# Will this change to a Trainium2 kernel pass its check?

The kernel runs 3 model parts in a row (vitl, musicgen, llama1b) on the 8 cores of one Trainium2 chip. It is written with Tile and Bass and kept as a source tree under src/, which a build step joins into one file. The check builds it, runs it in the instruction-level simulator with the race detector on, and compares the outputs with a reference. The source before the change passes.

## The change

~~~diff
--- a/src/schedule.py
+++ b/src/schedule.py
@@ -89,10 +89,9 @@
     fold.products(k, "vitl_fold", [vitl_mlp.products(v)], 3)
     consts.fill(k, 4, 2, v.wo[:, 0:512])
     vitl_attn.divide(k, v, 1)
-    vitl_attn.turn(k, v, 1, (0,))
     own[0].sums()
     k.stream.some(3, "load_w1", behind=[first.recv[1]], depth=3)
-    vitl_attn.turn(k, v, 1, (1,))
+    vitl_attn.turn(k, v, 1)
     own[0].scales()
     fold.biases(k, "vitl_fold_out", [vitl_mlp.products(v)], 3)
     vitl_mlp.prepare(k, v)
@@ -125,9 +124,9 @@
     out[0].open()
     mg_prepare.source_flip(k, m)
     mg_prepare.scale(k, m, "wk", "g_a", range(4))
-    mg_prepare.source(k, m)
     consts.fill(k, 3, 3, v.wo[:, 0:512])
     out[0].sums()
+    mg_prepare.source(k, m)
     k.stream.some(4, "load_w2", behind=[first.recv[1]], depth=3)
     consts.fill(k, 2, 3, v.wo[:, 0:512])
     out[0].scales()
@@ -195,8 +194,8 @@
     x.scatter_half(first)
     mg_attn.peaks(k, m, 1)
     cross[0].open()
+    cross[0].sums()
     fold.products(k, "mg_fold_m", mg_prepare.products(m, "mlp"), 3)
-    cross[0].sums()
     k.stream.some(4, "load_w4", behind=[first.recv[1]], depth=3)
     cross[0].scales()
     fold.biases(k, "mg_fold_m_out", mg_prepare.products(m, "mlp"), 3)
~~~

## Review

The change moves one turn part, one source and one sums in src/schedule.py. What stands before and after the first two places in lines 80 to 159?

~~~text
$ cat -n src/schedule.py | sed -n '80,159p'
80	    consts.fill(k, 8, 4, v.wk[:, 0:4, :])
81	    vitl_attn.divide(k, v, 0)
82	    vitl_attn.turn(k, v, 0)
83	    vitl_attn.weigh(k, v, 0)
84	    vitl_attn.project(k, v, 0)
85	    x.scatter_half(first)
86	    vitl_attn.peaks(k, v, 1)
87	    own[0].open()
88	    k.gains.spread(3)
89	    fold.products(k, "vitl_fold", [vitl_mlp.products(v)], 3)
90	    consts.fill(k, 4, 2, v.wo[:, 0:512])
91	    vitl_attn.divide(k, v, 1)
92	    vitl_attn.turn(k, v, 1, (0,))
93	    own[0].sums()
94	    k.stream.some(3, "load_w1", behind=[first.recv[1]], depth=3)
95	    vitl_attn.turn(k, v, 1, (1,))
96	    own[0].scales()
97	    fold.biases(k, "vitl_fold_out", [vitl_mlp.products(v)], 3)
98	    vitl_mlp.prepare(k, v)
99	    vitl_attn.weigh(k, v, 1)
100	    own[0].normalize()
101	    own[0].leave()
102	    x.normed(first)
103	    vitl_attn.project(k, v, 1)
104	    x.scatter_half(second)
105	    own[0].low()
106	    vitl_mlp.scale(k, v)
107	    consts.preload(k, F.Sigmoid)
108	    fold.products(k, "mg_fold", mg_prepare.products(m, "attn"), 3)
109	    fold.biases(k, "mg_fold_out", mg_prepare.products(m, "attn"), 3)
110	    own[1].open()
111	    consts.fill(k, 8, 2, v.wo[:, 0:512])
112	    vitl_mlp.up(k, v, 0)
113	    k.stream.some(7, "load_c2", behind=[first.hT])
114	    own[1].sums()
115	    vitl_mlp.down(k, v, 0, (0,))
116	    mg_prepare.scale(k, m, "wq", "g_a", range(4))
117	    vitl_mlp.down(k, v, 0, (1,))
118	    x.scatter_half(first)
119	    own[1].scales()
120	    own[1].normalize()
121	    own[1].leave()
122	    x.normed(second)
123	    mg_prepare.scale(k, m, "wq", "g_a", range(4, 8))
124	    own[1].low()
125	    out[0].open()
126	    mg_prepare.source_flip(k, m)
127	    mg_prepare.scale(k, m, "wk", "g_a", range(4))
128	    mg_prepare.source(k, m)
129	    consts.fill(k, 3, 3, v.wo[:, 0:512])
130	    out[0].sums()
131	    k.stream.some(4, "load_w2", behind=[first.recv[1]], depth=3)
132	    consts.fill(k, 2, 3, v.wo[:, 0:512])
133	    out[0].scales()
134	    consts.fill(k, 2, 3, v.wo[:, 0:512])
135	    out[0].normalize()
136	    out[0].leave()
137	    x.normed(first)
138	    mg_prepare.scale(k, m, "wk", "g_a", range(4, 8))
139	    vitl_mlp.up(k, v, 1)
140	    fold.products(k, "mg_fold_c", mg_prepare.products(m, "cross"), 3)
141	    mg_prepare.scale(k, m, "wv", "g_a")
142	    fold.biases(k, "mg_fold_c_out", mg_prepare.products(m, "cross"), 3)
143	    consts.preload(k, F.Exp)
144	    consts.fill(k, 3, 3, v.wo[:, 0:512])
145	    return out[1]
146	def musicgen(k, v, m, l, merging, out):
147	    x, (first, second) = k.x, k.half
148	    own = [mg_own.attention(k, h, v.y[h]) for h in (0, 1)]
149	    cross = [mg_own.cross(k, h) for h in (0, 1)]
150	    result = mg_own.result(k, 0)
151	    mg_attn.heads(k, m, 0)
152	    k.stream.some(7, "load_c3", behind=[first.hT])
153	    k.pool_after(first.hT)
154	    seen = x.gather_rows(6, v.y[0], first.rows, 24, hold=True)
155	    mg_attn.peaks(k, m, 0)
156	    vitl_mlp.down_pe(k, v, 1, (0,))
157	    mg_attn.divide(k, m, 0)
158	    mg_attn.turn(k, m, 0)
159	    vitl_mlp.down_out(k, v, 1, (0,))
~~~

Lines 80 to 159 show two of the places: turn for half 1 at 92 and 95, source at 128 before fill and sums. The change itself shows the third, products before sums. Where are turn, source, source_flip, products, biases, sums, open, scales and some defined?

~~~text
$ grep -rnE 'def (turn|source|source_flip|products|biases|sums|open|scales|some|fill|divide|prepare)\b|^class ' src
src/vitl/mlp.py:6:def products(p):
src/vitl/mlp.py:8:def prepare(k, p):
src/vitl/attn.py:9:def divide(k, p, h, tiles=BOTH):
src/vitl/attn.py:11:def turn(k, p, h, tiles=BOTH):
src/vitl/plan.py:5:class Plan:
src/vitl/enter.py:14:def scales(k, p):
src/musicgen/cross.py:18:def divide(k, p, h, tiles=BOTH):
src/musicgen/cross.py:20:def turn(k, p, h, tiles=BOTH):
src/musicgen/attn.py:15:def divide(k, p, h, tiles=BOTH):
src/musicgen/attn.py:17:def turn(k, p, h, tiles=BOTH):
src/musicgen/plan.py:3:class Plan:
src/musicgen/prepare.py:4:def source_flip(k, p):
src/musicgen/prepare.py:14:def source(k, p):
src/musicgen/prepare.py:25:def products(p, name):
src/common/mix.py:3:def turn(k, name, w, values, tiles=(0, 1)):
src/common/mix.py:63:def products(k, s, w, t, pairs):
src/common/norm.py:2:class Moments:
src/common/owner.py:5:class Own:
src/common/owner.py:11:    def open(self):
src/common/owner.py:20:    def sums(self):
src/common/owner.py:42:    def scales(self):
src/common/arena.py:39:class Arena:
src/common/work.py:3:class Half:
src/common/core.py:6:class Count:
src/common/core.py:13:class Section:
src/common/core.py:34:class Core:
src/common/banks.py:2:class Banks:
src/common/stream.py:4:class Stream:
src/common/stream.py:13:    def some(self, n, name, behind=(), depth=DEPTH):
src/common/consts.py:4:class Consts:
src/common/consts.py:87:def fill(k, n, bank, rows=None):
src/common/vectors.py:3:class Gains:
src/common/vectors.py:32:class Columns:
src/common/fold.py:2:def products(k, name, parts, bank):
src/common/fold.py:13:def biases(k, name, parts, bank):
src/common/exchange.py:3:class Exchange:
src/common/softmax.py:32:def divide(k, name, w, keys, tiles=(0, 1)):
src/build.py:43:class Module:
src/llama1b/merge.py:22:class Merging:
src/llama1b/merge.py:26:    def some(self, n, half):
(41 lines in all)
~~~

The grep gives src/common/owner.py line 20 for sums, src/common/mix.py line 3 for turn and src/musicgen/prepare.py line 14 for source. What do the Own methods read, write and wait for?

~~~text
$ cat -n src/common/owner.py | sed -n '1,80p'
1	from src.common.ops import A, F, QUAD, quarter
2	COLS = slice(0, 256)
3	def both(k, w):
4	    return [(k.consts.ident[:], w.top[:]), (k.consts.ident[:], w.low[:])]
5	class Own:
6	    def __init__(self, k, name, w, parts, out, norm=True):
7	        self.k, self.name, self.w, self.parts, self.out, self.norm = k, name, w, parts, out, norm
8	        self.bank, self.side = (k.banks.of(w.h, 0, i) for i in (0, 1))
9	    def section(self, step):
10	        return self.k.section(f"{self.name}_{step}")
11	    def open(self):
12	        k, c = self.k, self.k.consts
13	        with self.section("open") as s:
14	            for i, (lhsT, rows) in enumerate(self.parts):
15	                ins = k.nc.tensor.matmul(self.bank[:, COLS], lhsT=lhsT, rhs=rows, start=i == 0, stop=False)
16	            if self.norm:
17	                ins = k.nc.tensor.matmul(self.side[:, 0:2], lhsT=c.unit[:], rhs=c.eps[:, 0:2], start=True, stop=False)
18	            s.pe(ins)
19	            s.until(s.pe, self.bank, *k.tensors_of(*(x for pair in self.parts for x in pair)), *([self.side, c.unit, c.eps] if self.norm else []))
20	    def sums(self):
21	        k, nc, w, m, bank = self.k, self.k.nc, self.w, self.w.moments, self.bank
22	        with self.section("sums") as s:
23	            for t in (0, 1):
24	                for q in range(4):
25	                    ins = nc.tensor.matmul(bank[QUAD * q : QUAD * q + QUAD, COLS], lhsT=k.consts.sel[:, t, :], rhs=w.recv[t][:, quarter(q)],
26	                                           start=False, stop=t == 1)
27	            free = s.pe.sem, s.pe(ins)
28	            if self.norm:
29	                dve = s.dve
30	                nc.vector.wait_ge(*free)
31	                n = dve(nc.vector.bn_stats(out=m.raw[:, 0, :], in_=bank[:, COLS]))
32	                free = dve.sem, n
33	                nc.vector.wait_ge(dve.sem, n)
34	                n = dve(nc.vector.bn_aggr(out=m.mv[:], in_=m.raw[:, 0, :]))
35	                nc.vector.wait_ge(dve.sem, n)
36	                dve(nc.vector.scalar_tensor_tensor(out=m.mv[:, 1:2], in0=m.mv[:, 0:1], scalar=m.mv[:, 0:1], in1=m.mv[:, 1:2], op0=A.mult, op1=A.add))
37	                s.until(dve, m.raw, m.mv)
38	            nc.scalar.wait_ge(*free)
39	            s.act(nc.scalar.activation(out=self.out[:], in_=bank[:, COLS], func=F.Copy))
40	            s.until(s.act, self.out, bank)
41	            s.until(s.pe, *w.recv, k.consts.sel)
42	    def scales(self):
43	        k, nc, m, side = self.k, self.k.nc, self.w.moments, self.side
44	        with self.section("scales") as s:
45	            p = s.pe(nc.tensor.matmul(side[:, 0:2], lhsT=k.consts.avg[:], rhs=m.mv[:], start=False, stop=True))
46	            nc.vector.wait_ge(s.pe.sem, p)
47	            n = s.dve(nc.vector.tensor_copy(out=m.rs[:, 0:2], in_=side[:, 0:2]))
48	            nc.vector.wait_ge(s.dve.sem, n)
49	            s.dve(nc.vector.tensor_copy(out=m.mean[:], in_=m.rs[:, 0:1]))
50	            s.ends(s.dve, m.mean)
51	            n = s.dve(nc.vector.scalar_tensor_tensor(out=m.rs[:, 2:3], in0=m.rs[:, 0:1], scalar=m.rs[:, 0:1], in1=m.rs[:, 1:2],
52	                                                     op0=A.mult, op1=A.subtract, reverse1=True))
53	            nc.gpsimd.wait_ge(s.dve.sem, n)
54	            s.pool(nc.gpsimd.tensor_tensor(out=m.rs[:, 3:4], in0=m.rs[:, 2:3], in1=k.consts.power[:], op=A.pow))
55	            s.until(s.pe, m.mv, k.consts.avg)
56	            s.until(s.dve, side)
57	            s.until(s.pool, m.rs, k.consts.power)
58	    def normalize(self):
59	        nc, w, m = self.k.nc, self.w, self.w.moments
60	        with self.section("norm") as s:
61	            n = s.dve(nc.vector.tensor_scalar(out=w.centred[:], in0=self.bank[:, COLS], scalar1=m.mean[:], scalar2=None, op0=A.subtract))
62	            nc.vector.wait_ge(s.dve.sem, n)
63	            s.dve(nc.vector.tensor_scalar(out=w.yn[:], in0=w.centred[:], scalar1=m.rs[:, 3:4], scalar2=None, op0=A.mult))
64	            s.until(s.dve, w.yn, w.centred, m.mean, m.rs, self.bank)
65	    def leave(self):
66	        spread(self.k, f"{self.name}_leave", self.w, self.w.yn, self.k.consts.comp, self.w.yT)
67	    def low(self):
68	        w = self.w
69	        with self.section("low") as s:
70	            s.dve(self.k.nc.vector.tensor_tensor(out=w.low[:], in0=self.bank[:, COLS], in1=self.out[:], op=A.subtract))
71	            s.until(s.dve, w.low, self.out, self.bank)
72	def spread(k, name, w, rows, sel, out):
73	    nc, side = k.nc, k.banks.of(w.h, 0, 1)
74	    n = sel.shape[1]
75	    with k.section(name) as s:
76	        for e in (0, 1):
77	            ins = nc.tensor.matmul(side[:, 128 + n * e : 128 + n * e + n], lhsT=rows[:, e::2], rhs=sel[:], start=True, stop=True)
78	        nc.vector.wait_ge(s.pe.sem, s.pe(ins))
79	        s.dve(nc.vector.tensor_copy(out=out[:].rearrange("p (q e i) -> p e q i", q=4, e=2),
80	                                    in_=side[:, 128 : 128 + 2 * n].rearrange("p (e q i) -> p e q i", q=4, e=2)))
~~~

The Own methods come from src/common/owner.py; turn in src/common/mix.py is the second side of the first move. Which tiles, banks and engines does turn use, for one tile part and for both?

~~~text
$ cat -n src/common/mix.py | sed -n '1,80p'
1	from src.common.banks import b16
2	from src.common.ops import A, F, LEFT, RIGHT, TILE, flat_tiles, group, tile
3	def turn(k, name, w, values, tiles=(0, 1)):
4	    nc = k.nc
5	    with k.section(f"{name}_turn{w.h}") as s:
6	        for t in tiles:
7	            vs = values(t)
8	            bank, n = b16(k.banks.of(w.h, t, 0)), vs[0][1]
9	            for head in (0, 1):
10	                for i in range(len(vs)):
11	                    col = (head * len(vs) + i) * TILE
12	                    ins = nc.tensor.transpose(bank[0:n, col : col + TILE], w.probs[t][:, head, n * i : n * i + n], k.consts.ident[0:TILE, 0:TILE])
13	            p, cols = s.pe(ins), 2 * len(vs) * TILE
14	            dst, src = w.flipT[t][0:n, 0:cols], bank[0:n, 0:cols]
15	            if t == 0 or w.h:
16	                nc.scalar.wait_ge(s.pe.sem, p)
17	                s.act(nc.scalar.activation(out=dst, in_=src, func=F.Copy))
18	            else:
19	                nc.vector.wait_ge(s.pe.sem, p)
20	                s.dve(nc.vector.tensor_copy(out=dst, in_=src))
21	            s.ends(s.act if t == 0 or w.h else s.dve, w.flipT[t], bank_of(k, w, t))
22	        s.until(s.pe, *(w.probs[t] for t in tiles), k.consts.ident)
23	def bank_of(k, w, t):
24	    return k.banks.of(w.h, t, 0)
25	def mix(k, name, w, values, bias, in_a_row=False, tiles=(0, 1)):
26	    nc = k.nc
27	    with k.section(f"{name}_mix{w.h}") as s:
28	        for t in tiles:
29	            bank, vs = k.banks.of(w.h, t, 1), values(t)
30	            for head in (0, 1):
31	                r = slice(64 * head, 64 * head + 64)
32	                for i, (v, n) in enumerate(vs):
33	                    col = (head * len(vs) + i) * TILE
34	                    ins = nc.tensor.matmul(bank[r, 0:TILE], lhsT=v[0:n, r], rhs=w.flipT[t][0:n, col : col + TILE], start=i == 0, stop=i == len(vs) - 1)
35	            n = s.pe(ins)
36	            src, dst = bank[:, 0:TILE], w.mixT[:, tile(t)]
37	            if in_a_row:
38	                src = src.rearrange("p (r t i) -> p r t i", r=4, t=2)
39	                dst = flat_tiles(w.mixT[:])[:, :, 4 * t : 4 * t + 4, :].rearrange("p t r i -> p r t i")
40	            if w.h:
41	                nc.scalar.wait_ge(s.pe.sem, n)
42	                s.act(nc.scalar.activation(out=dst, in_=src, func=F.Identity, bias=bias, scale=1.0))
43	            else:
44	                nc.vector.wait_ge(s.pe.sem, n)
45	                s.dve(nc.vector.tensor_scalar(out=dst, in0=src, scalar1=bias, scalar2=None, op0=A.add))
46	            s.until(s.act if w.h else s.dve, bank)
47	        s.until(s.pe, *(w.flipT[t] for t in tiles), *k.tensors_of(*(v for t in tiles for v, _ in values(t))))
48	        s.until(s.act if w.h else s.dve, w.mixT, *k.tensors_of(bias))
49	def project(k, name, w, wo, tiles=(0, 1)):
50	    with k.section(f"{name}_project{w.h}") as s:
51	        for t in tiles:
52	            send_tile(k, s, w, t, [(w.mixT[:, tile(t)], wo[:])])
53	        s.until(s.pe, w.mixT, wo)
54	def send_tile(k, s, w, t, pairs):
55	    nc = k.nc
56	    n = products(k, s, w, t, pairs)
57	    nc.scalar.wait_ge(s.pe.sem, n - 1)
58	    s.act(nc.scalar.activation(out=w.send[t][:, LEFT], in_=k.banks.of(w.h, t, 0)[0:TILE, :], func=F.Copy))
59	    nc.vector.wait_ge(s.pe.sem, n)
60	    s.dve(nc.vector.tensor_copy(out=w.send[t][:, RIGHT], in_=k.banks.of(w.h, t, 1)[0:TILE, :]))
61	    s.ends(s.act, w.send[t], k.banks.of(w.h, t, 0))
62	    s.ends(s.dve, w.send[t], k.banks.of(w.h, t, 1))
63	def products(k, s, w, t, pairs):
64	    for i, cols in enumerate((LEFT, RIGHT)):
65	        n = group(k, s, k.banks.of(w.h, t, i)[0:TILE, :], [(lhsT, rhs[:, cols]) for lhsT, rhs in pairs])
66	    return n
67	def take_out(k, name, w, tiles=(0, 1)):
68	    with k.section(name) as s:
69	        for t in tiles:
70	            for i, cols in enumerate((LEFT, RIGHT)):
71	                s.act(k.nc.scalar.activation(out=w.send[t][:, cols], in_=k.banks.of(w.h, t, i)[0:TILE, :], func=F.Copy))
72	                s.ends(s.act, k.banks.of(w.h, t, i))
73	            s.ends(s.act, w.send[t])
~~~

The grep placed source_flip at line 4 and source at line 14 of src/musicgen/prepare.py. Which PSUM bank, SBUF tiles and engines does source use, and which of them does source_flip fill?

~~~text
$ cat -n src/musicgen/prepare.py | sed -n '1,60p'
1	from src.common.banks import b16
2	from src.common import fold
3	from src.common.ops import F, group
4	def source_flip(k, p):
5	    nc, bank = k.nc, k.banks[2]
6	    with k.section("mg_source_flip") as s:
7	        b = b16(bank)
8	        for j in range(6):
9	            ins = nc.tensor.transpose(b[:, 128 * j : 128 * j + 128], p.mem[:, j::6], k.consts.ident[:])
10	        nc.scalar.wait_ge(s.pe.sem, s.pe(ins))
11	        s.act(nc.scalar.activation(out=p.memT[:].rearrange("p j t -> p (j t)"), in_=b[:, 0:768], func=F.Copy))
12	        s.until(s.pe, p.mem, k.consts.ident)
13	        s.until(s.act, p.memT, bank)
14	def source(k, p):
15	    nc, bank = k.nc, k.banks[2]
16	    with k.section("mg_source") as s:
17	        group(k, s, bank[:, 0:128], [(p.ck[:, j, :], p.memT[:, j, :]) for j in range(6)])
18	        n = group(k, s, bank[:, 128:256], [(p.memT[:, j, :], p.cv[:, j, :]) for j in range(6)])
19	        nc.vector.wait_ge(s.pe.sem, n)
20	        s.dve(nc.vector.tensor_copy(out=p.kT[:], in_=bank[:, 0:128]))
21	        s.dve(nc.vector.tensor_copy(out=p.v[:], in_=bank[:, 128:256]))
22	        s.dve(nc.vector.memset(p.zero[:], 0.0))
23	        s.until(s.pe, p.memT, p.ck, p.cv)
24	        s.until(s.dve, p.kT, p.v, p.zero, bank)
25	def products(p, name):
26	    return {"attn": [([p.wq, p.wk, p.wv], "b_a", p.bias, None)], "cross": [([p.cq], "b_c", p.cbias, None)], "mlp": [([p.up], "b_m", p.ubias, None)]}[name]
27	def scale(k, p, name, gain, tiles=range(8)):
28	    fold.scale(k, f"mg_scale_{name}", [getattr(p, name)], gain, tiles)
~~~

The lists show that PSUM banks are handed out in src/common/banks.py, class Banks at line 2. How is a bank placed there?

~~~text
$ cat -n src/common/banks.py | sed -n '1,80p'
1	from src.common.ops import BF16, F32
2	class Banks:
3	    def __init__(self, nc):
4	        self.t = [nc.alloc_psum_tensor(f"bank{i}", [128, 512], F32) for i in range(8)]
5	    def of(self, half, tile, i):
6	        return self.t[4 * half + 2 * tile + i]
7	    def half(self, half):
8	        return self.t[4 * half : 4 * half + 4]
9	    def __getitem__(self, i):
10	        return self.t[i]
11	def b16(bank):
12	    return bank[:].bitcast(BF16)
~~~

The grep listed class Core at line 34 of src/common/core.py with Count at line 6 and Section at line 13. How do these set waits and counts?

~~~text
$ cat -n src/common/core.py | sed -n '1,80p'
1	from concourse import mybir
2	from src.common.arena import Arena
3	from src.common.banks import Banks
4	ENGINES = ("pe", "act", "dve", "pool", "sp")
5	SETS = 4
6	class Count:
7	    def __init__(self, sem):
8	        self.sem, self.n = sem, 0
9	    def __call__(self, ins, by=1):
10	        ins.then_inc(self.sem, by)
11	        self.n += by
12	        return self.n
13	class Section:
14	    def __init__(self, core, name):
15	        self.core, self.name, self.done, self.last = core, name, {}, []
16	        turn = core.turn % SETS
17	        core.turn += 1
18	        self.counts = self.pe, self.act, self.dve, self.pool, self.sp = [Count(s) for s in core.sets[turn]]
19	    def __enter__(self):
20	        self.guard = self.core.tc.tile_critical(name=self.name, done=self.done)
21	        self.guard.__enter__()
22	        return self
23	    def ends(self, count, *tensors):
24	        self.done.setdefault((count.sem, count.n), []).extend(t[:] for t in tensors)
25	    def until(self, count, *tensors):
26	        self.last.append((count, tensors))
27	    def rest(self, *tensors):
28	        self.last += [(count, tensors) for count in self.counts]
29	    def __exit__(self, *exc):
30	        for count, tensors in [*self.last, *((count, ()) for count in self.counts)]:
31	            if count.n:
32	                self.done.setdefault((count.sem, count.n), []).extend(t[:] for t in tensors)
33	        return self.guard.__exit__(*exc)
34	class Core:
35	    def __init__(self, tc, ins, outs):
36	        self.tc, self.nc, self.ins, self.outs = tc, tc.nc, ins, outs
37	        self.arena, self.banks = Arena(tc.nc), Banks(tc.nc)
38	        self.sets = [[tc.alloc_semaphore(f"s{i}_{e}") for e in ENGINES] for i in range(SETS)]
39	        self.turn = 0
40	    def section(self, name):
41	        return Section(self, name)
42	    def half_banks(self, h):
43	        return [self.banks.of(h, 1, i) for i in (0, 1)]
44	    def pool_after(self, tensor):
45	        g = self.nc.gpsimd
46	        with self.section("pool_after") as s:
47	            g.keepalive_nop([g.lower_ap(tensor[:])])
48	            s.pool(g.nop())
49	            s.until(s.pool, tensor)
50	    def tensors_of(self, *views, but=()):
51	        found = {v.tensor.name: v.tensor for v in (x[:] for x in views)}
52	        for t in but:
53	            found.pop(t[:].tensor.name, None)
54	        return list(found.values())
~~~

Bank reads are settled: turn for half 1 uses banks 4 and 6, source 2, Own of half 0 banks 0 and 1. Core line 38 allocates 4 semaphore sets and lines 16 to 18 take them in turn, so one section fewer shifts them for the later sections. The open hazards are a shifted semaphore set and memory shared by moved tiles; memory sharing lies with class Arena at src/common/arena.py line 39. Which regions overlap there?

~~~text
$ cat -n src/common/arena.py | sed -n '1,80p'
1	from src.common.ops import BF16, F32
2	SIZE = {BF16: 2, F32: 4}
3	BASE, END = 16512, 229344
4	KB = 1024
5	WEIGHTS = {
6	    "vitl_wq": 2 * KB, "vitl_wk": 2 * KB, "vitl_wv": 2 * KB, "vitl_wo": 2 * KB,
7	    "vitl_up": 8 * KB, "vitl_down": 8 * KB,
8	    "mg_wq": 2 * KB, "mg_wk": 2 * KB, "mg_wv": 2 * KB, "mg_wo": 2 * KB,
9	    "mg_cq": 2 * KB, "mg_ck": 1536, "mg_cv": 1536, "mg_co": 2 * KB,
10	    "mg_up": 8 * KB, "mg_down": 8 * KB,
11	    "llama_gate": 32 * KB, "llama_up": 32 * KB, "llama_down": 32 * KB,
12	}
13	WORK = {
14	    "all": 2 * 4 * KB,
15	    "hT": 2 * 3 * KB,
16	    "send": 4 * 2 * KB,
17	    "recv": 4 * 2 * KB,
18	    "probs": 4 * 1536,
19	    "flipT": 4 * 1536,
20	    "heads": 3840,
21	    "own": 2 * 2 * KB,
22	    "const": 7 * KB,
23	}
24	def _ends(start, sizes):
25	    out = {}
26	    for name, size in sizes.items():
27	        out[name] = (start, start + size)
28	        start += size
29	    return out, start
30	PLAN, _w = _ends(0, WEIGHTS)
31	_work, _top = _ends(_w, WORK)
32	PLAN |= _work
33	PLAN["vitl_entry"] = PLAN["llama_down"]
34	PLAN["vitl_y"] = PLAN["mg_ck"]
35	PLAN["vitl_rows"] = (PLAN["vitl_wq"][0], PLAN["vitl_wo"][1])
36	PLAN["mg_rows"] = (PLAN["mg_wq"][0], PLAN["mg_wo"][1])
37	PLAN["llama_hid"] = (PLAN["vitl_up"][0], PLAN["vitl_down"][1])
38	assert BASE + _top <= END, BASE + _top - END
39	class Arena:
40	    def __init__(self, nc):
41	        self.nc, self.used = nc, {}
42	    def place(self, region, name, shape, dtype, at=None):
43	        lo, hi = PLAN[region]
44	        size = SIZE[dtype]
45	        for n in shape[1:]:
46	            size *= n
47	        if at is None:
48	            at = self.used.get(region, 0)
49	            self.used[region] = at + (size + 31) // 32 * 32
50	        assert lo + at + size <= hi, (region, name, at, size, hi - lo)
51	        return self.nc.alloc_sbuf_tensor_at(name, list(shape), dtype, offset=BASE + lo + at)
~~~

The arena answer weighs most: line 34 of src/common/arena.py puts vitl_y on the bytes of mg_ck, and source reads p.ck. Which lines of src name the vitl_y region, y tiles, or the mg_ck and mg_cv regions, and at which size and dtype?

~~~text
$ grep -rnE 'vitl_y|\.y\b|mg_ck|mg_cv|\.ck\b|\.cv\b|"ck"|y\[h\]|w_ck' src
src/main.py:8:        ("musicgen", ("w_q", "w_k", "w_v", "w_cq", "w_ck", "w_cv", "w_up"), ("w_o", "w_co", "w_down"), ()),
src/vitl/plan.py:14:        self.y = [a.place("vitl_y", f"vitl_y{h}", [128, 256], BF16) for h in (0, 1)]
src/vitl/own.py:7:    return Own(k, f"vitl_out{h}", k.half[h], [*both(k, k.half[h]), bias(k, p.b_down)], p.y[h])
src/musicgen/plan.py:8:        self.ck, self.cv = (a.place(f"mg_{n}", f"mg_{n}", [128, 6, 128], BF16) for n in ("ck", "cv"))
src/musicgen/plan.py:25:        return [(self.mem, i["mem"][:, :]), (self.ck, source("w_ck")), (self.cv, source("w_cv")),
src/musicgen/prepare.py:17:        group(k, s, bank[:, 0:128], [(p.ck[:, j, :], p.memT[:, j, :]) for j in range(6)])
src/musicgen/prepare.py:18:        n = group(k, s, bank[:, 128:256], [(p.memT[:, j, :], p.cv[:, j, :]) for j in range(6)])
src/musicgen/prepare.py:23:        s.until(s.pe, p.memT, p.ck, p.cv)
src/schedule.py:148:    own = [mg_own.attention(k, h, v.y[h]) for h in (0, 1)]
src/schedule.py:154:    seen = x.gather_rows(6, v.y[0], first.rows, 24, hold=True)
src/schedule.py:270:    seen = x.gather_rows(7, v.y[1], second.rows, 24, hold=True)
src/schedule.py:281:    x.gather_rows(4, l.y, l.all, 12)
src/common/arena.py:9:    "mg_cq": 2 * KB, "mg_ck": 1536, "mg_cv": 1536, "mg_co": 2 * KB,
src/common/arena.py:34:PLAN["vitl_y"] = PLAN["mg_ck"]
src/llama1b/down.py:37:        s.act(nc.scalar.activation(out=p.y[:], in_=bank[:], func=F.Copy))
src/llama1b/down.py:39:        s.until(s.act, p.y, bank)
src/llama1b/plan.py:15:        self.y = hid("y", [128, 512])
~~~

src/vitl/own.py line 7 makes p.y[h] the out of result, and src/vitl/plan.py line 14 places y[0] in vitl_y as [128, 256] BF16. The rotation of semaphore sets is still open after the first move drops a section. What do the docs say of tile_critical?

~~~text
$ grep -rnE 'tile_critical|manual_schedule|alloc_sbuf_tensor_at|keepalive_nop' docs
(library or docs, not printed)
~~~

docs/trainium-docs/programming-models/02-tile.md lines 118 to 176 cover sections. What do they say of aliases and reused semaphores?

~~~text
$ cat -n docs/trainium-docs/programming-models/02-tile.md | sed -n '118,178p'
(library or docs, not printed)
~~~

What the simulator does with a read of bytes that another alias has since written is open. What does the library say of check_uninitialized_reads in the simulator?

~~~text
$ grep -rnE 'check_uninitialized_reads|[Uu]ninitialized (read|SBUF|memory)|overlap-kill|reads? of (a )?(dead|stale|killed)|since been (over)?written' lib/concourse
(library or docs, not printed)
~~~

The last search shows that check_uninitialized_reads defaults to True in the simulator; it does not show how a read through an older alias is reported, so bad read over wrong values is likely, not proved. Still open beside it is the complete list of semaphore users. What does the check on the changed kernel report?

## Verdict

1. The change merges vitl_attn.turn for half 1 into one section after own[0].sums, moves mg_prepare.source behind out[0].sums, and moves the mg_fold_m products behind cross[0].sums.
2. First move: turn uses banks 4 and 6, probs and flipT of half 1 (mix.py 8 to 22). The sums of own[0] use bank 0, recv, moments and their out tile (owner.py 20 to 41). One section fewer shifts the four sets of core.py 38. No conflict was found; not every semaphore user was listed.
3. Third move: sums use bank 0 and stay ahead of load_w4. The out tile of cross was not read, so this stays open at low weight.
4. Second move: source uses bank 2 and sums bank 0, so the banks do not meet. But arena.py 34 sets vitl_y on mg_ck. plan.py 14 of vitl places y[0] first there, 256 columns of 2 bytes, 512 bytes from offset 0, on ck[:, 0:2, :]. own.py 7 makes y[0] the out of result, which owner.py 39 writes.
5. Before, source read ck (prepare.py 17) ahead of that write, and the alias rule of 02-tile.md 153 and 154 held the write back. Now the write is traced first, so the same rule makes the read of ck wait for y[0]. It is no race, but ck[:, 0:2, :] is gone. The simulator checks uninitialized reads by default, so a bad read is likely; wrong values remain the alternative.

Forecast: bad read.

## The check

~~~text
tile_stack_vitl_musicgen_llama1b.py: 37 modules, 1473 lines
E   concourse.bass_interp.WorkerFailure: Worker process crashed during simulation: 1 (exit code 1), 3 (exit code 1), 4 (exit code 1), 5 (exit code 1), 6 (exit code 1)
E   Worker 1 raised RuntimeError: Attempt to read data for sbuf tensor timed_kernel/mg_ck_188 (id: 100) accessed memory that's potentially conflicting with
E     - timed_kernel/vitl_y0_164 (debug: Some(OpDebugInfo(OpDebugInfoData { op_name: None, tensorizer_id: None, filename: Some("tile_stack_vitl_musicgen_llama1b.py"), lineno: Some(77), bass_funcname: Some("common_arena__Arena.place"), kernel_name: Some("test_tile_stack_vitl_musicgen_llama1b:timed_kernel"), 
E    [len(self.mem_ids) = 170]
E   caused by RuntimeError: in instruction I-1252: OpDebugInfo(OpDebugInfoData { op_name: None, tensorizer_id: None, filename: Some("tile_stack_vitl_musicgen_llama1b.py"), lineno: Some(24), bass_funcname: Some("common_ops__group"), kernel_name: Some("test_tile_stack_vitl_musicgen_llama1b:timed_kernel"), 
E   (The other workers' errors are in this exception's `raised`, and on stderr.)
1 failed
~~~

## Finding the cause

The run confirms the read of mg_ck in group after vitl_y0 was written on its bytes. One cure that keeps the moved source is another place of 512 bytes for y[0]. What does src/llama1b/plan.py place in the region all and in the others?

~~~text
$ cat -n src/llama1b/plan.py | sed -n '1,50p'
1	from src.common.ops import BF16, F32
2	from src.common.stream import behind_own
3	from src.llama1b.config import ROWS
4	class Plan:
5	    def __init__(self, k):
6	        a, ins = k.arena, k.ins
7	        self.ins = {n.removeprefix("llama1b_"): ins[n] for n in ins if n.startswith("llama1b_")}
8	        pieces = lambda n, shape: [a.place(f"llama_{n}", f"llama_{n}{i}", shape, BF16, at=8192 * i) for i in range(4)]
9	        self.gate, self.up = pieces("gate", [128, 4, 1024]), pieces("up", [128, 4, 1024])
10	        self.down = pieces("down", [128, 2, 2048])
11	        hid = lambda name, shape, dtype=BF16: a.place("llama_hid", f"l_{name}", shape, dtype)
12	        many = lambda n, name, *spec: [hid(f"{name}{i}", *spec) for i in range(n)]
13	        self.hidT = many(4, "hidT", [128, 2, ROWS])
14	        self.g, self.u, self.act = (many(2, name, [128, 2, ROWS], F32) for name in ("g", "u", "act"))
15	        self.y = hid("y", [128, 512])
16	        self.odd = hid("odd", [128, ROWS])
17	        self.square, self.root = hid("square", [128, 8, ROWS]), hid("root", [ROWS, 2], F32)
18	        self.parts, self.scale = hid("parts", [ROWS, 2, ROWS]), hid("scale", [128, ROWS], F32)
19	        self.xg = many(2, "xg", [128, 4, ROWS])
20	        self.diag = a.place("all", "l_diag", [128, 2, 8, 128], BF16, at=0)
21	        self.xT = a.place("hT", "l_xT", [128, 8, 8, 12], BF16, at=0)
22	        w = k.half[0]
23	        self.send, self.recv = w.send, w.recv
24	        self.all = a.place("all", "l_all", [ROWS, 2048], BF16)
25	        g = self.ins["g_m"]
26	        self.gains = [("g0", g[0:1024]), ("g1", g[1024:2048])]
27	    def wide(self, name):
28	        w = self.ins[name]
29	        for half in (0, 1):
30	            rows = behind_own(w[1024 * half : 1024 * half + 1024, :])
31	            for q in (0, 2):
32	                yield rows[:, q : q + 2, :]
33	    def loads(self):
34	        rows = self.ins["w_down"][:, :].rearrange("(m p) e -> p m e", p=128)
35	        gate, up = (list(zip(t, self.wide(n))) for t, n in ((self.gate, "w_gate"), (self.up, "w_up")))
36	        return [w[i] for t in (0, 1) for w in (gate, up) for i in (t, t + 2)] + [(t, rows[:, 2 * i : 2 * i + 2, :]) for i, t in enumerate(self.down)]
~~~

The placements of the llama plan are one part; other files may place tiles as well. Which lines of src call place, and in which regions, so that free bytes for y[0] can be found?

~~~text
$ grep -rnE 'place\(|entry\(|hid\(|OWN =|TILE =|HALF =|QUAD =' src
src/vitl/plan.py:9:        self.wq, self.wk, self.wv = (a.place(f"vitl_{n}", f"vitl_{n}", [128, 8, 128], BF16) for n in ("wq", "wk", "wv"))
src/vitl/plan.py:10:        self.wo = a.place("vitl_wo", "vitl_wo", [128, 1024], BF16)
src/vitl/plan.py:11:        self.up = a.place("vitl_up", "vitl_up", [128, 8, 512], BF16)
src/vitl/plan.py:12:        self.down = a.place("vitl_down", "vitl_down", [128, 4, 1024], BF16)
src/vitl/plan.py:13:        entry = lambda name, shape, dtype=BF16: a.place("vitl_entry", name, shape, dtype)
src/vitl/plan.py:14:        self.y = [a.place("vitl_y", f"vitl_y{h}", [128, 256], BF16) for h in (0, 1)]
src/vitl/plan.py:15:        self.xown = [entry(f"xown{h}", [96, 256]) for h in (0, 1)]
src/vitl/plan.py:16:        self.scaled = [entry(f"xscaled{h}", [128, 192], F32) for h in (0, 1)]
src/vitl/plan.py:17:        self.b_o, self.b_down = (a.place("const", f"vitl_{n}", [4, 256], BF16) for n in ("b_o", "b_down"))
src/vitl/plan.py:18:        self.gate = [a.place("flipT", f"vitl_gate{m}", [128, 192], F32, at=768 * m) for m in range(4)]
src/vitl/plan.py:23:        self.bup = a.place("const", "vitl_up_bias", [128, 4], F32)
src/vitl/plan.py:24:        self.bgate = a.place("const", "vitl_gate_bias", [128, 4], F32)
src/musicgen/plan.py:7:        self.wq, self.wk, self.wv, self.cq = (a.place(f"mg_{n}", f"mg_{n}", [128, 8, 128], BF16) for n in ("wq", "wk", "wv", "cq"))
src/musicgen/plan.py:8:        self.ck, self.cv = (a.place(f"mg_{n}", f"mg_{n}", [128, 6, 128], BF16) for n in ("ck", "cv"))
src/musicgen/plan.py:9:        self.wo, self.co = (a.place(f"mg_{n}", f"mg_{n}", [128, 1024], BF16) for n in ("wo", "co"))
src/musicgen/plan.py:10:        self.up = a.place("mg_up", "mg_up", [128, 8, 512], BF16)
src/musicgen/plan.py:11:        self.down = a.place("mg_down", "mg_down", [128, 4, 1024], BF16)
src/musicgen/plan.py:12:        self.mem = a.place("vitl_entry", "mem", [128, 768], BF16)
src/musicgen/plan.py:13:        self.memT = a.place("vitl_entry", "memT", [128, 6, 128], BF16)
src/musicgen/plan.py:14:        self.kT = a.place("heads", "mem_kT", [128, 128], BF16)
src/musicgen/plan.py:15:        self.v = a.place("heads", "mem_v", [128, 128], BF16)
src/musicgen/plan.py:16:        self.bias = a.place("const", "mg_bias", [128, 3], F32)
src/musicgen/plan.py:17:        self.cbias = a.place("const", "mg_cbias", [128, 1], F32)
src/musicgen/plan.py:18:        self.ubias = a.place("const", "mg_ubias", [128, 4], F32)
src/musicgen/plan.py:19:        self.zero = a.place("const", "mg_zero", [128, 1], F32)
src/common/norm.py:4:        self.raw = k.arena.place(region, f"{name}_raw", [128, n, 6], F32)
src/common/norm.py:5:        self.mv = k.arena.place(region, f"{name}_mv", [128, 2 * n], F32)
src/common/norm.py:6:        self.rs = k.arena.place(region, f"{name}_rs", [128, 4 * n], F32)
src/common/norm.py:7:        self.mean = k.arena.place(region, f"{name}_mean", [128, 1], F32)
src/common/arena.py:42:    def place(self, region, name, shape, dtype, at=None):
src/common/work.py:6:        tiles = lambda region, name: [place(region, f"{name}{2 * h + t}", [TILE, 1024], BF16, at=(2 * h + t) * 2048) for t in (0, 1)]
src/common/work.py:8:        self.rows = place("vitl_rows", f"vitl_rows{h}", [128, 8, 256], BF16)
src/common/work.py:9:        self.rows1 = place("mg_rows", f"mg_rows{h}", [128, 8, 256], BF16)
src/common/work.py:10:        self.hT = place("hT", f"hT{h}", [128, 8, 8, OWN], BF16)
src/common/work.py:11:        self.qT = place("heads", f"qT{h}", [128, HALF], BF16)
src/common/work.py:12:        self.kT = place("heads", f"kT{h}", [128, HALF], BF16)
src/common/work.py:13:        self.v = place("heads", f"v{h}", [TILE, 2, 128], BF16)
src/common/work.py:14:        self.mixT = place("heads", f"mixT{h}", [128, HALF], BF16)
src/common/work.py:15:        self.probs = [place("probs", f"probs{2 * h + t}", [TILE, 2, 384], BF16, at=(2 * h + t) * 1536) for t in (0, 1)]
src/common/work.py:16:        self.flipT = [place("flipT", f"flipT{2 * h + t}", [128, 768], BF16, at=(2 * h + t) * 1536) for t in (0, 1)]
(89 lines in all)
~~~

The placements show where bytes are taken; the lifetime of y[0] is the other side. Which lines of src/schedule.py read v.y, in lines 240 to 300?

~~~text
$ cat -n src/schedule.py | sed -n '240,300p'
240	    mg_cross.project(k, m, 1)
241	    x.scatter_half(second)
242	def llama1b(k, v, m, l, merging, outs):
243	    x, (first, second) = k.x, k.half
244	    cross, result = mg_own.cross(k, 1), mg_own.result(k, 1)
245	    llama_gate.gate(k, l, 0)
246	    k.stream.some(len(k.stream.parts), "load_last", behind=[l.xT], depth=4)
247	    store_half(k, outs[0], 0, first.rows)
248	    llama_rows.root(k, l)
249	    consts.preload(k, F.Silu)
250	    cross.open()
251	    llama_gate.gate(k, l, 1)
252	    llama_rows.scale(k, l)
253	    llama_gate.gate(k, l, 2)
254	    llama_gate.hidden(k, l, 0)
255	    cross.sums()
256	    llama_gate.gate(k, l, 3)
257	    llama_gate.hidden(k, l, 1)
258	    cross.scales()
259	    llama_gate.hidden(k, l, 2)
260	    llama_gate.hidden(k, l, 3)
261	    cross.normalize()
262	    llama_down.down(k, l, (0,))
263	    cross.leave()
264	    x.normed(second)
265	    consts.preload(k, F.Gelu_apprx_tanh)
266	    cross.low()
267	    k.pool_after(l.hidT[3])
268	    x.gather_rows(6, first.top, first.rows1, 24)
269	    seen = x.gather_rows(7, v.y[1], second.rows, 24, hold=True)
270	    llama_down.down(k, l, (1, 2))
271	    mg_mlp.up(k, m, 1)
272	    llama_down.down(k, l, (3,))
273	    for q in (0, 1):
274	        x.scatter(q, l.send[q], l.recv[q])
275	    store_half(k, outs[1], 0, first.rows1)
276	    mg_mlp.down(k, m, 1)
277	    seen()
278	    x.scatter_half(second)
279	    llama_down.own(k, l)
280	    x.gather_rows(4, l.y, l.all, 12)
281	    store_half(k, outs[0], 1, second.rows)
282	    result.open()
283	    for at in (0, 48):
284	        k.nc.sync.dma_start(out=outs[2][at : at + 48, :], in_=l.all[at : at + 48, :])
285	    result.sums()
286	    x.gather_rows(7, second.top, second.rows1, 24)
287	    store_half(k, outs[1], 1, second.rows1, [k.nc.sync, k.nc.scalar])
~~~

In src/llama1b/plan.py both l_diag and l_all start the region all and fill 4096 of its 8192 bytes; the list of places was cut at 40 lines. Which further lines of src name the region all or place tiles through another helper?

~~~text
$ grep -rnE '"all"|alloc_sbuf_tensor|arena\b|k\.arena|\bregion\b' src
src/vitl/plan.py:7:        a, ins = k.arena, k.ins
src/musicgen/plan.py:5:        a, ins = k.arena, k.ins
src/common/norm.py:3:    def __init__(self, k, region, name, n=1):
src/common/norm.py:4:        self.raw = k.arena.place(region, f"{name}_raw", [128, n, 6], F32)
src/common/norm.py:5:        self.mv = k.arena.place(region, f"{name}_mv", [128, 2 * n], F32)
src/common/norm.py:6:        self.rs = k.arena.place(region, f"{name}_rs", [128, 4 * n], F32)
src/common/norm.py:7:        self.mean = k.arena.place(region, f"{name}_mean", [128, 1], F32)
src/common/arena.py:14:    "all": 2 * 4 * KB,
src/common/arena.py:42:    def place(self, region, name, shape, dtype, at=None):
src/common/arena.py:43:        lo, hi = PLAN[region]
src/common/arena.py:48:            at = self.used.get(region, 0)
src/common/arena.py:49:            self.used[region] = at + (size + 31) // 32 * 32
src/common/arena.py:50:        assert lo + at + size <= hi, (region, name, at, size, hi - lo)
src/common/arena.py:51:        return self.nc.alloc_sbuf_tensor_at(name, list(shape), dtype, offset=BASE + lo + at)
src/common/work.py:5:        place, self.h = k.arena.place, h
src/common/work.py:6:        tiles = lambda region, name: [place(region, f"{name}{2 * h + t}", [TILE, 1024], BF16, at=(2 * h + t) * 2048) for t in (0, 1)]
src/common/core.py:2:from src.common.arena import Arena
src/common/core.py:37:        self.arena, self.banks = Arena(tc.nc), Banks(tc.nc)
src/common/consts.py:6:        place = lambda name, shape, dtype=BF16: k.arena.place("const", name, shape, dtype)
src/common/vectors.py:7:        self.rows = k.arena.place("vitl_entry", f"{name}_rows", [n // 2, 256], BF16)
src/common/vectors.py:8:        self.raw = k.arena.place("const", f"{name}_raw", [128, n], BF16)
src/common/vectors.py:9:        self.wide = k.arena.place("const", f"{name}_wide", [128, n], F32)
src/common/vectors.py:36:        self.row = k.arena.place("vitl_entry", f"{layer}_row", [1, width], BF16)
src/common/vectors.py:37:        self.wide = k.arena.place("const", f"{layer}_columns", [128, width // 128], F32)
src/build.py:3:The modules import each other as usual, by full path: "from src.common.arena import place", "from src.common import arena".
src/llama1b/plan.py:6:        a, ins = k.arena, k.ins
src/llama1b/plan.py:20:        self.diag = a.place("all", "l_diag", [128, 2, 8, 128], BF16, at=0)
src/llama1b/plan.py:24:        self.all = a.place("all", "l_all", [ROWS, 2048], BF16)
~~~

The remaining calls of place in src/common and src/llama1b were cut off before. Which are they in src/common?

~~~text
$ grep -rnE 'place\(|place =|\.place\b' src/common
src/common/norm.py:4:        self.raw = k.arena.place(region, f"{name}_raw", [128, n, 6], F32)
src/common/norm.py:5:        self.mv = k.arena.place(region, f"{name}_mv", [128, 2 * n], F32)
src/common/norm.py:6:        self.rs = k.arena.place(region, f"{name}_rs", [128, 4 * n], F32)
src/common/norm.py:7:        self.mean = k.arena.place(region, f"{name}_mean", [128, 1], F32)
src/common/arena.py:42:    def place(self, region, name, shape, dtype, at=None):
src/common/work.py:5:        place, self.h = k.arena.place, h
src/common/work.py:6:        tiles = lambda region, name: [place(region, f"{name}{2 * h + t}", [TILE, 1024], BF16, at=(2 * h + t) * 2048) for t in (0, 1)]
src/common/work.py:8:        self.rows = place("vitl_rows", f"vitl_rows{h}", [128, 8, 256], BF16)
src/common/work.py:9:        self.rows1 = place("mg_rows", f"mg_rows{h}", [128, 8, 256], BF16)
src/common/work.py:10:        self.hT = place("hT", f"hT{h}", [128, 8, 8, OWN], BF16)
src/common/work.py:11:        self.qT = place("heads", f"qT{h}", [128, HALF], BF16)
src/common/work.py:12:        self.kT = place("heads", f"kT{h}", [128, HALF], BF16)
src/common/work.py:13:        self.v = place("heads", f"v{h}", [TILE, 2, 128], BF16)
src/common/work.py:14:        self.mixT = place("heads", f"mixT{h}", [128, HALF], BF16)
src/common/work.py:15:        self.probs = [place("probs", f"probs{2 * h + t}", [TILE, 2, 384], BF16, at=(2 * h + t) * 1536) for t in (0, 1)]
src/common/work.py:16:        self.flipT = [place("flipT", f"flipT{2 * h + t}", [128, 768], BF16, at=(2 * h + t) * 1536) for t in (0, 1)]
src/common/work.py:17:        self.hC = place("probs", f"hC{h}", [128, 8, HALF], BF16, at=3072 * h)
src/common/work.py:18:        self.hidT = place("probs", f"hidT{h}", [128, 4, HALF], BF16, at=3072 * h)
src/common/work.py:19:        self.peak, self.total, self.inv = ([place("const", f"{n}{2 * h + t}", [TILE, 2], F32) for t in (0, 1)] for n in ("peak", "total", "inv"))
src/common/work.py:20:        own = lambda name, cols: place("own", f"{name}{h}", [128, cols], BF16)
src/common/work.py:23:        self.centred = place("send", f"centred{h}", [128, 256], F32, at=4096 * h)
src/common/consts.py:6:        place = lambda name, shape, dtype=BF16: k.arena.place("const", name, shape, dtype)
src/common/consts.py:7:        self.ident = place("ident", [128, 128])
src/common/consts.py:8:        self.mask = place("mask", [TILE, TILE])
src/common/consts.py:9:        self.sel = place("sel", [TILE, 2, QUAD])
src/common/consts.py:10:        self.sel12 = place("sel12", [TILE, QUAD])
src/common/consts.py:11:        self.avg = place("avg", [128, 128], F32)
src/common/consts.py:12:        self.avg4 = place("avg4", [4 * OWN, 4 * OWN], F32)
src/common/consts.py:13:        self.perm = place("perm", [4 * OWN, 128])
src/common/consts.py:14:        self.comp = place("comp", [128, 4 * OWN])
src/common/consts.py:15:        self.odd = place("odd", [128, 2 * OWN])
src/common/consts.py:16:        self.pick = place("pick", [128, 2, 128])
src/common/consts.py:17:        self.bias = place("bias", [4, 128])
src/common/consts.py:18:        self.ones = place("ones", [1, OWN])
src/common/consts.py:19:        self.full = place("full", [128, 128])
src/common/consts.py:20:        self.power = place("power", [128, 1], F32)
src/common/consts.py:21:        self.unit = place("unit", [1, 128], F32)
src/common/consts.py:22:        self.eps = place("eps", [1, 4], F32)
src/common/consts.py:23:        self.row4 = place("row4", [4 * OWN, OWN], F32)
src/common/consts.py:24:        self.dummy = place("dummy", [1, 2], F32)
(45 lines in all)
~~~

The calls of place in src/llama1b count as well. Which lines there place tiles?

~~~text
$ grep -rnE 'place|alloc_' src/llama1b
src/llama1b/plan.py:8:        pieces = lambda n, shape: [a.place(f"llama_{n}", f"llama_{n}{i}", shape, BF16, at=8192 * i) for i in range(4)]
src/llama1b/plan.py:11:        hid = lambda name, shape, dtype=BF16: a.place("llama_hid", f"l_{name}", shape, dtype)
src/llama1b/plan.py:20:        self.diag = a.place("all", "l_diag", [128, 2, 8, 128], BF16, at=0)
src/llama1b/plan.py:21:        self.xT = a.place("hT", "l_xT", [128, 8, 8, 12], BF16, at=0)
src/llama1b/plan.py:24:        self.all = a.place("all", "l_all", [ROWS, 2048], BF16)
~~~

The grep over src shows that the region all is named for placement in src/llama1b/plan.py lines 20 and 24 alone, each 4096 bytes from offset 0, so the upper 4096 of the 8192 bytes hold no tile. Does the kernel pass with y placed there?

The message names a read of mg_ck in group that finds bytes last written through vitl_y0. src/common/arena.py line 34 puts vitl_y on the bytes of mg_ck, and src/vitl/plan.py line 14 places vitl_y0 first there: 256 columns of 2 bytes are 512 bytes from offset 0, where mg_ck[:, 0:2, :] lies. out[0].sums writes vitl_y0 at src/common/owner.py line 39, and mg_prepare.source reads ck at src/musicgen/prepare.py line 17. Before the change, source was traced first and read ck while it was whole. The change moves mg_prepare.source behind out[0].sums, and Tile's order of aliases then puts the write of vitl_y0 ahead of the read. The sharing of bytes no longer fits the order of use.

~~~diff
--- a/src/common/arena.py
+++ b/src/common/arena.py
@@ -31,7 +31,7 @@
 _work, _top = _ends(_w, WORK)
 PLAN |= _work
 PLAN["vitl_entry"] = PLAN["llama_down"]
-PLAN["vitl_y"] = PLAN["mg_ck"]
+PLAN["vitl_y"] = (PLAN["all"][0] + 4 * KB, PLAN["all"][1])
 PLAN["vitl_rows"] = (PLAN["vitl_wq"][0], PLAN["vitl_wo"][1])
 PLAN["mg_rows"] = (PLAN["mg_wq"][0], PLAN["mg_wo"][1])
 PLAN["llama_hid"] = (PLAN["vitl_up"][0], PLAN["vitl_down"][1])
~~~

The kernel likely passes: vitl_y0 and vitl_y1 take 1024 bytes in the upper half of the region all, which no other placement reaches, so ck stays whole for the moved source. All three moves stay. The two other moves likely open nothing.

~~~text
tile_stack_vitl_musicgen_llama1b.py: 37 modules, 1473 lines
Relative error of output 0 in the simulator: 3.860e-03
Relative error of output 1 in the simulator: 5.911e-03
Relative error of output 2 in the simulator: 6.882e-03
1 passed
~~~

## Why

In the changed kernel, src/common/arena.py line 34 puts vitl_y on the bytes of mg_ck, and src/vitl/plan.py line 14 places vitl_y0 first there, on the bytes of mg_ck[:, 0:2, :]. The change puts mg_prepare.source, which reads mg_ck, behind out[0].sums, which writes vitl_y0. The first run stopped in group at a read of mg_ck, reported as potentially conflicting with vitl_y0. With vitl_y in the upper half of the region all and all three moves kept, the second run passed, which bears out the shared bytes as the cause. No run tried each move alone.

The kernel held with source ahead of out[0].sums on shared bytes, failed with source behind it on shared bytes, and held with source behind it once vitl_y lay elsewhere.

Read before the verdict: src/schedule.py:80-159, src/common/owner.py:1-80, src/common/mix.py:1-80, src/musicgen/prepare.py:1-60, src/common/banks.py:1-80, src/common/core.py:1-80, src/common/arena.py:1-80, docs/trainium-docs/programming-models/02-tile.md:118-178.
